# Will this change to a Trainium2 kernel pass its check?

The kernel runs 3 model parts in a row (bertl, olmo1, exaone) on the 8 cores of one Trainium2 chip. It is written with Tile and Bass and kept as a source tree under src/, which a build step joins into one file. The check builds it, runs it in the instruction-level simulator with the race detector on, and compares the outputs with a reference. The source before the change passes.

## The change

~~~diff
--- a/src/bertl/config.py
+++ b/src/bertl/config.py
@@ -1,7 +1,8 @@
 NAMES = "x w_q b_q w_k b_k w_v b_v w_o b_o g_a b_a w_up b_up w_down b_down g_m b_m".split()
 VECTORS = "b_q b_k b_v b_o g_a b_a b_down g_m b_m b_up".split()
 BQ, BK, BV, BO, GA, BA, BD, GM, BM, BU = 0, 2, 4, 6, 14, 22, 30, 38, 46, 54
-VEC_ROWS = 86
+VEC_ROWS = 70
+OWN, PEER = 0, 1
 TOK = 96
 EPS = 0
 def tensors(k):
--- a/src/bertl/ffn.py
+++ b/src/bertl/ffn.py
@@ -1,51 +1,75 @@
 from src.bertl import plan
-from src.bertl.config import BD, BU, TOK
+from src.bertl.config import BD, BU, OWN, PEER, TOK
 from src.common import norms
-from src.common.banks import emptied, hold, keep_warm, work
+from src.common.banks import emptied, filled, hold, keep_warm, work
+from src.common.exchange import PAIR, to_peer
 from src.common.kit import ACT, ALU
 from src.common.stream import fetched, rows_view, slot
-def up(k):
-    for q in range(8):
+def up(k, who):
+    x = k.t[("h1", "h1_peer")[who]]
+    for q in range(4):
         w = rows_view(slot(k, plan.N_UP + q), 8, 512)
         fetched(k, k.pe, plan.N_UP + q)
         for a in range(2):
-            b, r = work(plan.W_UP + 2 * q + a)
+            b, r = work(plan.W_UP + 8 * who + 2 * q + a)
             k.pe.wait_ge(k.free[b], r)
             if q + a == 0:
-                keep_warm(k, b, 10)
-                k.pe.wait_ge(k.sem("b_h1"), 8)
+                start(k, who, b)
             for z in range(2):
                 i = 2 * a + z
                 for m in range(8):
-                    mm = k.pe.matmul(k.bank[b][:, z * TOK : z * TOK + TOK], w[:, m, i * 128 : i * 128 + 128], k.t["h1"][:, m, :], start=m == 0, stop=m == 7)
+                    mm = k.pe.matmul(k.bank[b][:, z * TOK : z * TOK + TOK], w[:, m, i * 128 : i * 128 + 128], x[:, m, :], start=m == 0, stop=m == 7)
             mm.then_inc(k.ready[b])
             k.act.wait_ge(k.ready[b], r + 1)
             for z in range(2):
                 i = 4 * q + 2 * a + z
-                op = k.act.activation(k.t["hid"][:, i, :], k.bank[b][:, z * TOK : z * TOK + TOK], ACT.Gelu_apprx_tanh, bias=k.t["b_vec"][:, BU + i : BU + i + 1])
+                op = k.act.activation(k.t["hid"][:, who, i, :], k.bank[b][:, z * TOK : z * TOK + TOK], ACT.Gelu_apprx_tanh, bias=k.t["b_vec"][:, BU + i : BU + i + 1])
             op.then_inc(k.free[b])
-def down(k):
-    banks = [hold(plan.L_DOWN + z) for z in range(2)]
-    for b, r in banks:
+def start(k, who, b):
+    if who == PEER:
+        k.pe.wait_ge(k.sem("r_b_h1"), PAIR)
+        return
+    keep_warm(k, b, 10)
+    k.pe.wait_ge(k.sem("b_h1"), 8)
+    k.pool.wait_ge(k.sem("b_h1"), 8)
+    to_peer(k, k.t["h1_peer"][:].rearrange("p m c -> p (m c)"), k.t["h1"][:].rearrange("p m c -> p (m c)"), "r_b_h1")
+def down(k, who):
+    uses = [plan.L_DOWN + 2 * (who == OWN) + z for z in range(2)]
+    for u in uses:
+        b, r = hold(u)
         k.pe.wait_ge(k.free[b], r)
-    for q in range(8):
+    for q in range(4):
         w = rows_view(slot(k, plan.N_DOWN + q), 4, 1024)
         fetched(k, k.pe, plan.N_DOWN + q)
         for a in range(2):
-            b, r = work(plan.W_UP + 2 * q + a)
-            k.pe.wait_ge(k.free[b], r + 1)
+            k.pe.wait_ge(*emptied(k, work, plan.W_UP + 8 * who + 2 * q + a))
         for i in range(4):
             for m in range(8):
-                out = k.bank[banks[m // 4][0]][:, m % 4 * TOK : m % 4 * TOK + TOK]
-                mm = k.pe.matmul(out, w[:, i, m * 128 : m * 128 + 128], k.t["hid"][:, 4 * q + i, :], start=q + i + m % 4 == 0,
-                                 stop=q == 7 and i == 3 and m % 4 == 3, skip_group_check=True)
-                if q == 7 and i == 3 and m % 4 == 3:
-                    mm.then_inc(k.ready[banks[m // 4][0]])
-        if q < 7:
+                b, r = hold(uses[m // 4])
+                mm = k.pe.matmul(k.bank[b][:, m % 4 * TOK : m % 4 * TOK + TOK], w[:, i, m * 128 : m * 128 + 128], k.t["hid"][:, who, 4 * q + i, :],
+                                 start=q + i + m % 4 == 0, stop=q == 3 and i == 3 and m % 4 == 3, skip_group_check=True)
+                if q == 3 and i == 3 and m % 4 == 3:
+                    mm.then_inc(k.ready[b])
+        if q < 3 and who == OWN:
             mm.then_inc(k.sem("b_down_read"))
+    (send_part if who == PEER else residual)(k, uses)
+def send_part(k, uses):
+    for z, u in enumerate(uses):
+        b, r = hold(u)
+        engine = (k.act, k.dve)[z]
+        engine.wait_ge(*filled(k, hold, u))
+        dst, src = k.t["y_part"][:, 4 * z : 4 * z + 4, :], k.bank[b][:, : 4 * TOK].rearrange("p (m c) -> p m c", m=4)
+        copy = k.act.copy(dst, src) if z == 0 else k.dve.tensor_copy(dst, src)
+        copy.then_inc(k.free[b])
+        k.pool.wait_ge(*emptied(k, hold, u))
+    to_peer(k, k.t["y_peer"][:].rearrange("p m c -> p (m c)"), k.t["y_part"][:].rearrange("p m c -> p (m c)"), "r_b_y")
     k.dve.wait_ge(k.sem("b_x1n"), 8)
+    k.dve.wait_ge(k.sem("r_b_y"), PAIR)
+    k.dve.tensor_tensor(k.t["x1n"][:], k.t["x1n"][:], k.t["y_peer"][:], ALU.add).then_inc(k.sem("b_x1n"))
+def residual(k, uses):
+    k.dve.wait_ge(k.sem("b_x1n"), 9)
     for m in range(8):
-        b, r = banks[m // 4]
+        b, r = hold(uses[m // 4])
         if m % 4 == 0:
             k.dve.wait_ge(k.ready[b], r + 1)
         op = k.dve.scalar_tensor_tensor(k.t["y"][:, m, :], k.bank[b][:, m % 4 * TOK : m % 4 * TOK + TOK], k.t["b_vec"][:, BD + m : BD + m + 1],
@@ -53,6 +77,6 @@
         op.then_inc(k.free[b] if m % 4 == 3 else k.sem("b_y"))
         if m % 4 == 3:
             k.dve.wait_ge(k.sem("b_y"), m - m // 4)
-            k.dve.wait_ge(*emptied(k, hold, plan.L_DOWN + m // 4))
+            k.dve.wait_ge(*emptied(k, hold, uses[m // 4]))
             norms.add_tiles(k, k.t["y"][:, m - 3 : m + 1, :], k.t["fsum"][:, m // 4, :])
 
--- a/src/bertl/loads.py
+++ b/src/bertl/loads.py
@@ -13,10 +13,10 @@
     out.append(Load([(v[:64], src[:64]), (v[64:], src[64:])], filled(k, work, plan.W_QKV + 6)))
     for i in range(2):
         out.append(block(k, plan.N_O + i, w["w_o"][i * 512 : i * 512 + 512, :], 4, 1024, filled(k, work, plan.W_OUT + 7)))
-    for q in range(8):
-        out.append(block(k, plan.N_UP + q, w["w_up"][:, q * 512 : q * 512 + 512], 8, 512, filled(k, work, plan.W_UP + 2 * q + 1)))
-    for q in range(8):
-        read = (k.sem("b_down_read"), q + 1) if q < 7 else filled(k, hold, plan.L_DOWN + 1)
+    for q in range(4):
+        out.append(block(k, plan.N_UP + q, w["w_up"][:, q * 512 : q * 512 + 512], 8, 512, filled(k, work, plan.W_UP + 8 + 2 * q + 1)))
+    for q in range(4):
+        read = (k.sem("b_down_read"), q + 1) if q < 3 else filled(k, hold, plan.L_DOWN + 3)
         out.append(block(k, plan.N_DOWN + q, w["w_down"][q * 512 : q * 512 + 512, :], 4, 1024, read))
     return out
 def fetch_block_rows(k, pid):
--- a/src/bertl/plan.py
+++ b/src/bertl/plan.py
@@ -14,8 +14,8 @@
 L_MIX = 0
 L_NORM_A = L_MIX + 2
 L_DOWN = L_NORM_A + 2
-L_NORM_M = L_DOWN + 2
+L_NORM_M = L_DOWN + 4
 L_END = L_NORM_M + 2
-N_QK, N_V, N_O, N_UP, N_DOWN = 0, 1, 2, 4, 12
-N_END = N_DOWN + 8
+N_QK, N_V, N_O, N_UP, N_DOWN = 0, 1, 2, 4, 8
+N_END = N_DOWN + 4
 
--- a/src/common/arena.py
+++ b/src/common/arena.py
@@ -9,8 +9,8 @@
     "ones_f": (1248, [128, 128], F32),
     "ones_h": (1760, [128, 2, 128], BF),
     "eps": (2272, [128, 2], F32),
-    "b_vec": (2304, [128, 86], F32),
-    "b_raw": (2656, [86, 128], BF),
+    "b_vec": (2304, [128, 70], F32),
+    "b_raw": (2656, [70, 128], BF),
     "scaled_bq": (2912, [128, 2], F32),
     "y0": (3072, [128, 8, 96], BF),
     "y0_rows": (4608, [96, 1024], BF),
@@ -42,7 +42,10 @@
     "rstd": (38560, [128, 2, 96], F32),
     "h1": (39328, [128, 8, 96], BF),
     "x1n": (40864, [128, 8, 96], F32),
-    "hid": (43936, [128, 32, 96], BF),
+    "hid": (43936, [128, 2, 16, 96], BF),
+    "h1_peer": (10752, [128, 8, 96], BF),
+    "y_peer": (12288, [128, 8, 96], F32),
+    "y_part": (68608, [128, 8, 96], F32),
     "y": (50080, [128, 8, 96], F32),
 }
 OLMO1 = {
@@ -63,8 +66,12 @@
     "trig_raw": (58112, [128, 2, 4, 2, 64], BF),
     "fsum": (60416, [128, 2, 96], F32),
     "stat2": (50688, [128, 3, 8], F32),
-    "part_o": (61440, [128, 2, 2048], BF),
-    "recv_o": (39936, [128, 2, 2048], BF),
+    "part_o0": (16384, [128, 2048], BF),
+    "part_o1": (69632, [128, 2048], BF),
+    "recv_o0": (39936, [128, 2048], BF),
+    "recv_o1": (44032, [128, 2048], BF),
+    "recv_o2": (61440, [128, 2048], BF),
+    "recv_o3": (65536, [128, 2048], BF),
     "ht": (0, [128, 2, 8, 16, 32], BF),
     "hid2": (16384, [128, 8, 256], BF),
     "gate": (20480, [128, 2, 256], F32),
--- a/src/common/exchange.py
+++ b/src/common/exchange.py
@@ -14,6 +14,13 @@
             k.pool.remote_dma(place(arm.logical % CORES), src, remote_sem=k.sem(arrival), local_sem=k.sem("rows_sent"), pid=peer.peer_pid,
                               routing_id=peer.peer_routing_id, dma_engine_mask=peer.peer_dma_mask)
             k.pool.sem_inc(k.sem(arrival), AT_RANK0)
+PAIR = 16
+def to_peer(k, out, src, arrival):
+    for arm in k.pool.switch_core_id(n=128):
+        peer = get_cc_xor_peer_info(arm.logical, 1)
+        assert peer.peer_dma_mask.bit_count() == PAIR
+        k.pool.remote_dma(out, src, remote_sem=k.sem(arrival), local_sem=k.sem("pair_sent"), pid=peer.peer_pid, routing_id=peer.peer_routing_id,
+                          dma_engine_mask=peer.peer_dma_mask)
 def rows_sent(k, sends):
     for arm in k.pool.switch_core_id(n=128):
         peer = route(arm.logical)
--- a/src/common/shards.py
+++ b/src/common/shards.py
@@ -2,6 +2,7 @@
 QUAD = ("core_b", "hbm")
 SPEC = {
     "bertl_w_q": (None, QUAD), "bertl_w_k": (None, QUAD), "bertl_w_v": (None, QUAD),
+    "bertl_w_up": (None, "hbm"), "bertl_b_up": ("hbm",), "bertl_w_down": ("hbm", None),
     "bertl_b_q": (QUAD,), "bertl_b_k": (QUAD,), "bertl_b_v": (QUAD,),
     "olmo1_w_q": (None, ALL), "olmo1_w_k": (None, ALL), "olmo1_w_v": (None, ALL), "olmo1_w_o": (ALL, None),
     "olmo1_w_gate": (None, ALL), "olmo1_w_up": (None, ALL), "olmo1_w_down": (ALL, None),
--- a/src/exaone/keys.py
+++ b/src/exaone/keys.py
@@ -15,9 +15,8 @@
     last.then_inc(k.ready[b])
     engine = (k.act, k.dve)[j % 2]
     engine.wait_ge(k.ready[b], r + 1)
-    if j < 4:
-        for t in (2, 3):
-            engine.wait_ge(k.sem(f"o_mid_sent{t}"), 16)
+    if j in (4, 5):
+        engine.wait_ge(k.sem("o_mid_sent3"), 16)
     dst = k.t["kt"][:, j, :]
     copy = k.act.copy(dst, out) if j % 2 == 0 else k.dve.tensor_copy(dst, out)
     copy.then_inc(k.free[b])
--- a/src/exaone/loads.py
+++ b/src/exaone/loads.py
@@ -14,7 +14,7 @@
         out.append(Load([(v[:, :4], src[:, :4]), (v[:, 4:], src[:, 4:])], release[z]))
     return out
 def keys(k):
-    return cache(k, before.N_KEYS, tensors(k)["k_past"], [filled(k, turn, base("keys", j, ring=1)) for j in (3, 7)])
+    return cache(k, before.N_KEYS, tensors(k)["k_past"], [filled(k, turn, base("keys", j, ring=1)) for j in (3, 5)])
 def weight_loads(k):
     w = tensors(k)
     out = [block(k, plan.N_Q, w["w_q"], 16, 256, None)]
--- a/src/olmo1/gate_up.py
+++ b/src/olmo1/gate_up.py
@@ -27,6 +27,8 @@
     if n >= 2:
         k.act.wait_ge(*emptied(k, work, base("gate", (n - 2) // 8, (n - 2) % 8)))
     k.act.activation(k.t["gate"][:, n % 2, :], ps[:, :256], ACT.Silu).then_inc(k.sem("o_gate"))
+    if n == 0:
+        k.dve.wait_ge(k.sem("o_mid_sent2"), 16)
     k.dve.wait_ge(k.sem("o_gate"), n + 1)
     k.dve.tensor_tensor(k.t["hid2"][:, i, :], k.t["gate"][:, n % 2, :], ps[:, 256:], ALU.mult).then_inc(k.free[b])
 
--- a/src/olmo1/oproj.py
+++ b/src/olmo1/oproj.py
@@ -1,5 +1,5 @@
-from src.common.banks import emptied, filled, hold, work
-from src.common.exchange import ARRIVED, CREDIT, give_credit, scatter
+from src.common.banks import emptied, hold, work
+from src.common.exchange import ARRIVED, scatter
 from src.common.kit import ALU
 from src.common.stream import fetched, rows_view, slot
 from src.olmo1 import plan
@@ -19,7 +19,7 @@
     engine.wait_ge(k.ready[b], r + 1)
     if t >= 2 and n < 2:
         engine.wait_ge(k.sem(f"o_mid_sent{t - 2}"), 16)
-    dst = k.t["part_o"][:, t % 2, n * 512 : n * 512 + 512]
+    dst = k.t[f"part_o{t % 2}"][:, n * 512 : n * 512 + 512]
     copy = k.act.copy(dst, k.bank[b]) if n % 2 == 0 else k.dve.tensor_copy(dst, k.bank[b])
     copy.then_inc(k.free[b])
     if n == 3:
@@ -27,21 +27,16 @@
 def send(k, t):
     for n in range(4):
         k.pool.wait_ge(*emptied(k, work, base("op", t, n)))
-    if t >= 2:
-        k.pool.wait_ge(k.sem(f"r_o_mid_credit{t - 2}"), CREDIT)
-    scatter(k, k.t["recv_o"][:, t % 2, :], k.t["part_o"][:, t % 2, :], f"r_o_mid{t}", "R (S c) f -> S (R c) f", sent=f"o_mid_sent{t}")
+    scatter(k, k.t[f"recv_o{t}"][:], k.t[f"part_o{t % 2}"][:], f"r_o_mid{t}", "R (S c) f -> S (R c) f", sent=f"o_mid_sent{t}")
 def add_up(k, t):
     b, r = work(base("sum", t))
     k.pe.wait_ge(k.sem(f"r_o_mid{t}"), ARRIVED)
     k.pe.wait_ge(k.free[b], r)
     for m in range(16):
-        mm = k.pe.matmul(k.bank[b][:, m * 16 : m * 16 + 16], k.t["recv_o"][:, t % 2, m * 128 : m * 128 + 128], k.tab["sum16"], start=True, stop=True)
+        mm = k.pe.matmul(k.bank[b][:, m * 16 : m * 16 + 16], k.t[f"recv_o{t}"][:, m * 128 : m * 128 + 128], k.tab["sum16"], start=True, stop=True)
     mm.then_inc(k.ready[b])
     k.dve.wait_ge(k.ready[b], r + 1)
     ps = k.bank[b][:, :256].rearrange("p (z m c) -> p z m c", z=2, m=8)
     res = k.t["y0"][:, :, 32 + t * 16 : 48 + t * 16].unsqueeze(1).to_broadcast([128, 2, 8, 16])
     k.dve.tensor_tensor(k.t["x2"][:, :, t * 16 : t * 16 + 16].rearrange("p (z m) c -> p z m c", z=2), ps, res, ALU.add).then_inc(k.free[b])
-    if t < 2:
-        k.pool.wait_ge(*filled(k, work, base("sum", t)))
-        give_credit(k, f"r_o_mid_credit{t}")
 
--- a/src/order.py
+++ b/src/order.py
@@ -10,8 +10,8 @@
     return out + [("mix", 1, 0), ("mix", 1, 1)]
 def ops(t):
     return [("op", t, n) for n in range(4)]
-MIDDLE = attention() + ops(2)[:3] + [("sum", 0)] + ops(2)[3:] + ops(3)[:3] + [("sum", 1)] + ops(3)[3:] + [("mean", 0), ("keys", 4), ("keys", 5), ("scale", 0)]
-MIDDLE += [("sum", 2), ("keys", 6), ("sum", 3), ("mean", 1), ("keys", 7), ("scale", 1)] + [("keys", j) for j in range(4)]
+MIDDLE = attention() + ops(2) + ops(3) + [("sum", 0), ("sum", 1), ("mean", 0), ("keys", 6), ("keys", 7), ("scale", 0)]
+MIDDLE += [("sum", 2), ("keys", 4), ("sum", 3), ("mean", 1), ("keys", 5), ("scale", 1)] + [("keys", j) for j in range(4)]
 G = [[(z, 1, i) for z in ("gate", "up")] for i in range(8)]
 D = [[("down", t, n) for n in range(4)] for t in range(4)]
 LAST = [(z, 0, i) for i in range(8) for z in ("gate", "up")] + D[0] + D[1] + [("red", 0), ("hand_over",)] + G[0] + [("rows", 0)]
--- a/src/schedule.py
+++ b/src/schedule.py
@@ -9,6 +9,7 @@
 from src.bertl import qkv as b_qkv
 from src.bertl import rows as b_rows
 from src.bertl import turn_x as b_turn_x
+from src.bertl.config import OWN, PEER, VEC_ROWS
 from src.bertl.config import VECTORS as B_VECTORS
 from src.bertl.config import tensors as b_tensors
 from src.common import arena, banks, constants, stream
@@ -78,16 +79,14 @@
     b_loads.fetch_own_rows(k, pid)
     stream.issue(k, loads, 2, 10)
     k.sp.wait_ge(k.sem("r_b_mix"), ARRIVED)
-    stream.issue(k, loads, 10, 23)
-    k.sp.wait_ge(k.sem("r_o_n"), ARRIVED)
-    stream.issue(k, loads, 23, 32)
+    stream.issue(k, loads, 10, 26)
     k.sp.wait_ge(k.sem("r_o_h1"), ARRIVED)
-    stream.issue(k, loads, 32, len(loads))
+    stream.issue(k, loads, 26, len(loads))
 def bertl(k):
     constants.make(k)
     b_turn_x.block_positions(k)
     b_qkv.project_qk(k)
-    constants.to_columns(k, k.t["b_raw"], k.t["b_vec"], 86, "b_vec_in", 160, b_plan.T_VEC)
+    constants.to_columns(k, k.t["b_raw"], k.t["b_vec"], VEC_ROWS, "b_vec_in", 160, b_plan.T_VEC)
     b_qkv.project_v(k)
     b_qkv.copy_out(k)
     b_turn_x.own_positions(k)
@@ -99,8 +98,10 @@
     b_oproj.run(k)
     b_norm_a.run(k)
     o_fold.diagonals(k)
-    b_ffn.up(k)
-    b_ffn.down(k)
+    for who in (OWN, PEER):
+        b_ffn.up(k, who)
+    for who in (PEER, OWN):
+        b_ffn.down(k, who)
     b_norm_m.run(k)
 def olmo1(k):
     o_handoff.run(k)
@@ -117,10 +118,11 @@
 STEPS |= {"d3": e_out.ffn_part, "fin": e_out.sum_ffn, "fin_norm": e_final.run, "fin_rows": e_final.rows}
 def end(k):
     k.pool.wait_ge(k.sem("sent"), SENT + 16 * 3)
-    k.pool.wait_ge(k.sem("credits_out"), 64)
+    k.pool.wait_ge(k.sem("credits_out"), 32)
     for t in range(4):
         k.pool.wait_ge(k.sem(f"o_mid_sent{t}"), 16)
         k.pool.wait_ge(k.sem(f"o_sent{t}"), 16)
+    k.pool.wait_ge(k.sem("pair_sent"), 32)
     rows_sent(k, 5)
     k.pool.sem_inc(k.sem("end"), 1)
 
~~~

## Review

The change halves the bertl feed-forward weights per core, adds a pair exchange of h1 and of partial sums, and gives olmo1 separate receive tiles. It places new tiles h1_peer, y_peer, y_part, part_o0, part_o1 and recv_o0 to recv_o3 at fixed offsets. This look reads the arena file to find which other tiles lie at those bytes.

~~~text
$ cat -n src/common/arena.py | sed -n '1,80p'
1	from src.common.kit import BF, F32
2	SLOTS, SLOT = 15, 8192
3	CONST, RING = 0, 11264
4	WORK = RING + SLOTS * SLOT
5	END = WORK + 78592
6	SIZE = {BF: 2, F32: 4}
7	CONSTANTS = {
8	    "tab": (0, [128, 612], BF),
9	    "ones_f": (1248, [128, 128], F32),
10	    "ones_h": (1760, [128, 2, 128], BF),
11	    "eps": (2272, [128, 2], F32),
12	    "b_vec": (2304, [128, 86], F32),
13	    "b_raw": (2656, [86, 128], BF),
14	    "scaled_bq": (2912, [128, 2], F32),
15	    "y0": (3072, [128, 8, 96], BF),
16	    "y0_rows": (4608, [96, 1024], BF),
17	    "trig": (6656, [128, 2, 512], BF),
18	    "o_vec": (8704, [128, 32], F32),
19	    "e_vec": (8832, [128, 32], F32),
20	    "e_gain": (8960, [128, 2], F32),
21	    "turn": (8992, [128, 3, 128], F32),
22	    "mean64": (10528, [128, 128], F32),
23	    "hid3": (11040, [128, 4, 16], BF),
24	    "one_col": (11168, [128, 1], F32),
25	}
26	BERTL = {
27	    "tab_f": (0, [128, 612], F32),
28	    "xb": (2560, [128, 3, 1024], BF),
29	    "xo": (8704, [96, 1024], BF),
30	    "xt": (10752, [128, 8, 384], BF),
31	    "xot": (16896, [128, 8, 96], BF),
32	    "q": (18432, [128, 2, 384], BF),
33	    "k": (19968, [128, 2, 384], BF),
34	    "v": (21504, [128, 3, 256], BF),
35	    "p": (23040, [128, 4, 384], BF),
36	    "pt": (26112, [128, 2, 3, 384], BF),
37	    "stat": (30720, [128, 3, 12], F32),
38	    "mix": (30880, [128, 8, 2, 3, 16], BF),
39	    "mixr": (32416, [128, 8, 96], BF),
40	    "x1": (33952, [128, 8, 96], F32),
41	    "sq": (37024, [128, 8, 96], BF),
42	    "rstd": (38560, [128, 2, 96], F32),
43	    "h1": (39328, [128, 8, 96], BF),
44	    "x1n": (40864, [128, 8, 96], F32),
45	    "hid": (43936, [128, 32, 96], BF),
46	    "y": (50080, [128, 8, 96], F32),
47	}
48	OLMO1 = {
49	    "nt": (0, [128, 8, 8, 64], BF),
50	    "nord": (8192, [128, 8, 512], BF),
51	    "ab": (16384, [128, 2, 2, 512], BF),
52	    "diag_g": (18432, [128, 16, 128], BF),
53	    "q2": (20480, [128, 2, 512], BF),
54	    "k2": (22528, [128, 2, 512], BF),
55	    "v2": (24576, [128, 4, 256], BF),
56	    "p2": (26624, [128, 4, 512], BF),
57	    "pt2": (30720, [128, 2, 1280], BF),
58	    "n0": (53248, [128, 8, 64], F32),
59	    "n0_sq": (55296, [128, 8, 64], BF),
60	    "nb": (56320, [128, 8, 64], BF),
61	    "root2": (50176, [128, 2, 64], F32),
62	    "o_raw": (57856, [32, 128], BF),
63	    "trig_raw": (58112, [128, 2, 4, 2, 64], BF),
64	    "fsum": (60416, [128, 2, 96], F32),
65	    "stat2": (50688, [128, 3, 8], F32),
66	    "part_o": (61440, [128, 2, 2048], BF),
67	    "recv_o": (39936, [128, 2, 2048], BF),
68	    "ht": (0, [128, 2, 8, 16, 32], BF),
69	    "hid2": (16384, [128, 8, 256], BF),
70	    "gate": (20480, [128, 2, 256], F32),
71	    "recv": (22528, [128, 2, 2048], BF),
72	    "part": (30720, [128, 2048], BF),
73	    "x2": (35840, [128, 16, 64], F32),
74	    "c2": (53248, [128, 2, 16, 32], F32),
75	    "sq2": (57344, [128, 2, 16, 32], BF),
76	    "hb": (59392, [128, 2, 16, 32], BF),
77	    "mix2": (48128, [128, 2, 512], BF),
78	    "y1t": (51200, [128, 4, 16, 16], BF),
79	    "rows0": (53248, [128, 2048], BF),
80	    "rows1": (57344, [128, 2048], BF),
~~~

The arena showed diag_g at 18432 to 22528, part_o at 61440 and mix2 at 48128. The printed lines stopped at 80. This look asks which exaone tiles lie at 61440 to 73728 and how the arena handles overlapping tiles.

~~~text
$ cat -n src/common/arena.py | sed -n '81,134p'
81	    "rows2": (0, [128, 2048], BF),
82	    "rows3": (4096, [128, 2048], BF),
83	    "kt": (61440, [128, 8, 1024], BF),
84	    "ones_g": (77824, [128, 128], F32),
85	}
86	EXAONE = {
87	    "dup": (61440, [128, 2, 3, 128], F32),
88	    "cs_raw": (64512, [1, 2, 32], BF),
89	    "cs": (64640, [1, 2, 128], F32),
90	    "e_raw": (65664, [32, 128], BF),
91	    "gain_raw": (65920, [2, 2, 64], BF),
92	    "turn_sin": (66176, [128, 3, 128], F32),
93	    "x3e": (39936, [128, 8, 256], BF),
94	    "o3e": (44032, [128, 8, 256], BF),
95	    "qf": (48128, [128, 3, 16], F32),
96	    "qf_sq": (48320, [128, 48], F32),
97	    "root3": (48512, [128, 2, 48], F32),
98	    "qr": (48896, [128, 5, 16], BF),
99	    "qp": (49056, [128, 8, 4, 16], BF),
100	    "stat3": (50688, [64, 8], F32),
101	    "prod": (50816, [64, 4, 16], F32),
102	    "vn": (51072, [16, 64], BF),
103	    "d3e": (61440, [128, 8, 256], BF),
104	    "p3": (65536, [64, 1024], BF),
105	    "pt3": (67584, [128, 8, 64], BF),
106	    "diag": (68608, [64, 16, 64], F32),
107	    "mix3": (72704, [64, 64], F32),
108	    "mix3e": (72960, [64, 4, 64], BF),
109	    "mt3": (73472, [128, 2, 16], BF),
110	    "sq3": (73536, [128, 16, 16], F32),
111	    "part3": (74560, [128, 16], F32),
112	    "t3": (74624, [128, 16, 16], F32),
113	    "x31": (75648, [128, 16, 16], F32),
114	    "x31b": (76672, [128, 16, 16], BF),
115	    "o3m": (77184, [128, 256], BF),
116	    "d3m": (65536, [128, 256], BF),
117	    "y2": (66048, [128, 16, 16], BF),
118	    "y2_rows": (68608, [16, 2048], BF),
119	    "gate3": (78336, [128, 4, 16], F32),
120	    "one_row": (67712, [1, 128], F32),
121	}
122	def place(k):
123	    nc = k.nc
124	    base = (nc.sbuf_base + 31) // 32 * 32
125	    slab = nc.alloc_sbuf_tensor("slab", [128, END // 4], F32)
126	    areas = [(CONST, RING, CONSTANTS), (WORK, END, BERTL), (WORK, END, OLMO1), (WORK, END, EXAONE)]
127	    areas.append((RING, WORK, {f"slot{i}": (i * SLOT, [128, SLOT // 2], BF) for i in range(SLOTS)}))
128	    for start, end, plan in areas:
129	        for name, (at, shape, dtype) in plan.items():
130	            size = SIZE[dtype]
131	            for n in shape[1:]:
132	                size *= n
133	            assert start + at + size <= end, name
134	            k.t[name] = nc.alloc_sbuf_tensor_at(name, shape, dtype, offset=base + start + at)
~~~

Exaone's dup, cs, e_raw, turn_sin and one_row lie in 61440 to 68224, where recv_o2 and recv_o3 now receive remote data; all areas but constants and slots share WORK with no overlap check. In which order does schedule.py run the setup, the exchanges and the loads?

~~~text
$ cat -n src/schedule.py | sed -n '30,109p'
30	from src.olmo1 import handoff as o_handoff
31	from src.olmo1 import loads as o_loads
32	from src.olmo1 import norm_m as o_norm_m
33	from src.olmo1 import oproj as o_oproj
34	from src.olmo1 import plan as o_plan
35	from src.olmo1 import qkv as o_qkv
36	from src.olmo1 import reduce as o_reduce
37	from src.olmo1 import trig as o_trig
38	from src.olmo1.config import tensors as o_tensors
39	from src.order import ORDER
40	def run(tc, ins, outs):
41	    k = Kit(tc, ins, outs)
42	    nc = tc.nc
43	    arena.place(k)
44	    banks.place(k)
45	    pid = k.sp.partition_id()
46	    k.dram["y0"] = nc.dram_tensor("y0_rows_dram", [768, 1024], BF)
47	    rows = [k.t[f"rows{t}"] for t in range(4)]
48	    done = {(k.sem("r_y0"), AT_RANK0): [k.dram["y0"][:, :]], (k.sem("y0_own"), 16): [k.dram["y0"][:, :]], (k.sem("y2_done"), 1): [k.t["y2_rows"][:]]}
49	    for t in range(4):
50	        done[k.sem(f"r_y1_{t}"), AT_RANK0] = [rows[t][:]]
51	    rest = [t[:] for n, t in k.t.items() if n != "y2_rows"]
52	    with tc.tile_critical(name="layers", done=done | {(k.sem("end"), 1): rest + [k.psum[:]]}):
53	        body(k, pid)
54	    for arm in tc.SwitchCoreId([mybir.EngineType.SP], n=128):
55	        if arm.logical % CORES == 0:
56	            nc.sync.dma_start(out=outs[0][:, :], in_=k.dram["y0"][:, :])
57	            for t in range(4):
58	                if t == 3:
59	                    nc.sync.dma_start(out=outs[2][:, :], in_=k.t["y2_rows"][:])
60	                nc.sync.dma_start(out=outs[1][t * 128 : t * 128 + 128, :], in_=rows[t][:])
61	def body(k, pid):
62	    constants.fetch(k)
63	    constants.fetch_rows(k, k.act, k.t["b_raw"], [b_tensors(k)[n] for n in B_VECTORS], "b_vec_in")
64	    k.pool.wait_ge(k.sem("full1"), 32)
65	    constants.fetch_rows(k, k.pool, k.t["o_raw"], [o_tensors(k)[n] for n in ("g_a", "g_m")], "o_vec_in")
66	    o_loads.fetch_small(k)
67	    e_loads.fetch_small(k)
68	    loads = b_loads.weight_loads(k) + o_loads.weight_loads(k, e_loads.keys(k)) + e_loads.weight_loads(k)
69	    stream_loads(k, loads, pid)
70	    bertl(k)
71	    olmo1(k)
72	    for step in ORDER:
73	        STEPS[step[0]](k, *step[1:])
74	    end(k)
75	def stream_loads(k, loads, pid):
76	    b_loads.fetch_block_rows(k, pid)
77	    stream.issue(k, loads, 0, 2)
78	    b_loads.fetch_own_rows(k, pid)
79	    stream.issue(k, loads, 2, 10)
80	    k.sp.wait_ge(k.sem("r_b_mix"), ARRIVED)
81	    stream.issue(k, loads, 10, 23)
82	    k.sp.wait_ge(k.sem("r_o_n"), ARRIVED)
83	    stream.issue(k, loads, 23, 32)
84	    k.sp.wait_ge(k.sem("r_o_h1"), ARRIVED)
85	    stream.issue(k, loads, 32, len(loads))
86	def bertl(k):
87	    constants.make(k)
88	    b_turn_x.block_positions(k)
89	    b_qkv.project_qk(k)
90	    constants.to_columns(k, k.t["b_raw"], k.t["b_vec"], 86, "b_vec_in", 160, b_plan.T_VEC)
91	    b_qkv.project_v(k)
92	    b_qkv.copy_out(k)
93	    b_turn_x.own_positions(k)
94	    b_attention.run(k)
95	    b_oproj.exchange(k)
96	    constants.to_columns(k, k.t["o_raw"], k.t["o_vec"], 32, "o_vec_in", 32, o_plan.T_VEC)
97	    o_trig.run(k)
98	    e_setup.run(k)
99	    b_oproj.run(k)
100	    b_norm_a.run(k)
101	    o_fold.diagonals(k)
102	    b_ffn.up(k)
103	    b_ffn.down(k)
104	    b_norm_m.run(k)
105	def olmo1(k):
106	    o_handoff.run(k)
107	    b_rows.run(k)
108	    o_fold.run(k)
109	    o_qkv.run(k)
~~~

Schedule.py ran setup at line 98, o-projection of bertl at 99, and loads behind r_b_mix, r_o_n and r_o_h1 at lines 80 to 85; the change drops the r_o_n wait on SP. How do slots, loads and rounds map in stream.py?

~~~text
$ cat -n src/common/stream.py | sed -n '1,20p'
1	from src.common.arena import SLOTS
2	class Load:
3	    def __init__(self, pieces, release):
4	        self.pieces, self.release = pieces, release
5	def slot(k, n):
6	    return k.t[f"slot{n % SLOTS}"]
7	def fetched(k, engine, n):
8	    engine.wait_ge(k.sem(f"full{n % SLOTS}"), 32 * (n // SLOTS + 1))
9	def rows_view(s, rows, cols):
10	    return s[:, : rows * cols].rearrange("p (m n) -> p m n", m=rows)
11	def block(k, n, source, rows, cols, release):
12	    v, src = rows_view(slot(k, n), rows, cols), source.rearrange("(m p) n -> p m n", p=128)
13	    half = rows // 2
14	    return Load([(v[:, :half], src[:, :half]), (v[:, half:], src[:, half:])], release)
15	def issue(k, loads, first, last):
16	    for n in range(first, last):
17	        if n >= SLOTS:
18	            k.sp.wait_ge(*loads[n - SLOTS].release)
19	        for view, src in loads[n].pieces:
20	            k.sp.dma_start(out=view, in_=src).then_inc(k.sem(f"full{n % SLOTS}"), 16)
~~~

Stream.py gave slot n modulo 15 and release by load n-15. This look asks how work, hold, filled and emptied in banks.py assign PSUM banks and rounds, since L_DOWN now spans four hold uses.

~~~text
$ cat -n src/common/banks.py | sed -n '1,24p'
1	from src.common.kit import BF, F32
2	WORK, TURN, HOLD = (0, 1, 2, 3), (4, 5), (6, 7)
3	def work(u):
4	    return WORK[u % 4], u // 4
5	def turn(u):
6	    return TURN[u % 2], u // 2
7	def hold(u):
8	    return HOLD[u % 2], u // 2
9	def place(k):
10	    k.psum = k.nc.alloc_psum_tensor("psum", [128, 4096], F32)
11	    k.bank = [k.psum[:, b * 512 : b * 512 + 512] for b in range(8)]
12	    k.ready = [k.sem(f"ready{b}") for b in range(8)]
13	    k.free = [k.sem(f"free{b}") for b in range(8)]
14	def half_words(k, b):
15	    return k.bank[b].bitcast(BF)
16	def keep_warm(k, b, n):
17	    for _ in range(n):
18	        k.pe.matmul(k.bank[b], k.tab["ident"], k.t["tab"][:, :512], start=True, stop=True)
19	def filled(k, ring, u):
20	    b, r = ring(u)
21	    return k.ready[b], r + 1
22	def emptied(k, ring, u):
23	    b, r = ring(u)
24	    return k.free[b], r + 1
~~~

Banks.py gave hold banks 6 and 7. What values do N_QKV, N_KEYS and the others take in olmo1's plan file?

~~~text
$ grep -rnE '^(N|W|L|T)_[A-Z, _]+ =|^[A-Z_, ]+=|^from|^def|base\(' src/olmo1/plan.py
1:from src.bertl import plan as before
2:W_FOLD = before.W_END
3:W_QKV = W_FOLD + 12
4:QKV_ORDER = "q0 k0 rq0 q1 rk0 k1 rq1 v0 rk1 v1 v2 v3".split()
5:W_END = W_QKV + len(QKV_ORDER)
6:T_VEC = before.T_NEXT
7:T_TRIG = T_VEC + 1
8:T_END = before.T_END
9:L_NORM = before.L_END
10:L_END = L_NORM + 2
11:N_QKV = before.N_END
12:N_KEYS = N_QKV + 3
13:N_O = N_KEYS + 2
14:N_GU = N_O + 1
15:N_DOWN = N_GU + 8
16:N_END = N_DOWN + 4
17:NTH = 2
~~~

With the new plan the numbers run QKV 12 to 14, KEYS 15 and 16, O 17, GU 18 to 25, DOWN 26 to 29, so loads ahead of r_o_h1 cover the steps before scale. For the pair exchange, h1_peer and y_peer take bytes 10752 to 15360, which lie inside both xt and nord: does the handoff read or write nt and nord?

~~~text
$ cat -n src/olmo1/handoff.py | sed -n '1,21p'
1	from src.common import norms
2	from src.common.banks import emptied, hold
3	from src.common.exchange import gather
4	from src.common.kit import ALU, over_tiles
5	from src.olmo1 import plan
6	from src.olmo1.config import EPS, TOK
7	def run(k):
8	    y0, n0, root = k.t["y0"][:, :, 32:96], k.t["n0"], k.t["root2"]
9	    ones = k.t["ones_h"][:, 0, :]
10	    k.pe.wait_ge(k.sem("b_y0"), 8)
11	    b, r = hold(plan.L_NORM)
12	    k.pe.wait_ge(k.free[b], r)
13	    for m in range(8):
14	        mm = k.pe.matmul(k.bank[b][:, :TOK], ones, y0[:, m, :], start=m == 0, stop=m == 7)
15	    mm.then_inc(k.ready[b])
16	    norms.center(k, y0, n0[:], 8, TOK, plan.L_NORM)
17	    norms.deviation(k, n0[:], k.t["n0_sq"][:], root, ones, k.t["eps"][:, EPS : EPS + 1], 8, TOK, plan.L_NORM + 1, plan.NTH, emptied(k, hold, plan.L_NORM))
18	    k.dve.wait_ge(k.sem("rooted"), plan.NTH + 1)
19	    k.dve.tensor_tensor(k.t["nb"][:], n0[:], over_tiles(root[:, 1, :], 8), ALU.mult).then_inc(k.sem("o_nb"))
20	    k.pool.wait_ge(k.sem("o_nb"), 1)
21	    gather(k, k.t["nt"][:].rearrange("p s m c -> p s (m c)"), k.t["nb"][:].rearrange("p m c -> p (m c)"), "r_o_n", "R p f -> S p R f")
~~~

Handoff.py gathers into nt under r_o_n and does not name nord; xt lies at the bytes of h1_peer and y_peer too. Which exchange in bertl's oproj.py stands between the xt reads on one core and the partner's h1 send?

~~~text
$ cat -n src/bertl/oproj.py | sed -n '1,32p'
1	from src.bertl import plan
2	from src.bertl.config import BO, TOK
3	from src.common import norms
4	from src.common.banks import emptied, hold, keep_warm, work
5	from src.common.exchange import ARRIVED, scatter
6	from src.common.kit import ALU
7	from src.common.stream import fetched, rows_view, slot
8	def exchange(k):
9	    for j in range(2):
10	        b, r = hold(plan.L_MIX + j)
11	        k.pool.wait_ge(k.free[b], r + 1)
12	    scatter(k, k.t["mixr"][:], k.t["mix"][:].rearrange("p s j t c -> p s (j t c)"), "r_b_mix", "R p S f -> S p R f", first=True)
13	def run(k):
14	    mixr = k.t["mixr"][:].rearrange("p (b g) (j c) -> p b g j c", b=2, j=2)
15	    for i in range(2):
16	        fetched(k, k.pe, plan.N_O + i)
17	    for m in range(8):
18	        b, r = work(plan.W_OUT + m)
19	        k.pe.wait_ge(k.free[b], r)
20	        if m == 0:
21	            keep_warm(k, b, 2)
22	            k.pe.wait_ge(k.sem("r_b_mix"), ARRIVED)
23	        for kk in range(8):
24	            w = rows_view(slot(k, plan.N_O + kk // 4), 4, 1024)
25	            mm = k.pe.matmul(k.bank[b][:, :TOK], w[:, kk % 4, m * 128 : m * 128 + 128], mixr[:, :, kk // 2, kk % 2, :], start=kk == 0, stop=kk == 7)
26	        mm.then_inc(k.ready[b])
27	        k.dve.wait_ge(k.ready[b], r + 1)
28	        k.dve.scalar_tensor_tensor(k.t["x1"][:, m, :], k.bank[b][:, :TOK], k.t["b_vec"][:, BO + m : BO + m + 1], k.t["xot"][:, m, :], ALU.add, ALU.add).then_inc(k.free[b])
29	        if m % 4 == 3:
30	            for i in range(m - 3, m + 1):
31	                k.dve.wait_ge(*emptied(k, work, plan.W_OUT + i))
32	            norms.add_tiles(k, k.t["x1"][:, m - 3 : m + 1, :], k.t["fsum"][:, m // 4, :])
~~~

The mix scatter is waited on by PE before x1, and nt is the target of the r_o_n gather. For the shared bytes it matters which source lines touch some of the tiles placed in 61440 to 73728 or at ab, diag_g and nord; which lines are these over the whole of src/?

~~~text
$ grep -rnE '"(ab|diag_g|nord|xt|kt|one_row|e_raw|gain_raw|cs_raw|dup|diag|p3|pt3|mix3|y2_rows)"\]|b_x1n|credit' src
src/olmo1/down.py:32:        k.pool.wait_ge(k.sem(f"r_o_credit{t - 2}"), CREDIT)
src/olmo1/reduce.py:2:from src.common.exchange import ARRIVED, give_credit, to_rank0
src/olmo1/reduce.py:17:        give_credit(k, f"r_o_credit{t}")
src/olmo1/fold.py:9:        k.dve.tensor_scalar(k.t["diag_g"][:, i, :], k.tab["ident"], k.t["o_vec"][:, GA + i : GA + i + 1], None, ALU.mult).then_inc(k.sem("o_diag"))
src/olmo1/fold.py:21:                k.pe.matmul(out, k.t["diag_g"][:, m, :], w[:, m, :], start=True, stop=False)
src/olmo1/fold.py:22:                mm = k.pe.matmul(out, k.t["diag_g"][:, 8 + m, :], w[:, 8 + m, :], start=False, stop=True)
src/olmo1/qkv.py:41:        op = k.dve.tensor_tensor(k.t["ab"][:, i % 2, z, :], k.bank[b][:], k.t["trig"][:, z, :], ALU.mult)
src/olmo1/qkv.py:46:    k.pe.matmul(k.bank[b][:], k.tab["ident"], k.t["ab"][:, i % 2, 0, :], start=True, stop=False)
src/olmo1/qkv.py:47:    k.pe.matmul(k.bank[b][:], k.tab["rot128"], k.t["ab"][:, i % 2, 1, :], start=False, stop=True).then_inc(k.ready[b])
src/olmo1/qkv.py:53:        k.dve.tensor_copy(k.t["nord"][:, m, :].rearrange("p (t s c) -> p t s c", t=4, s=8), nat[:, m]).then_inc(k.sem("o_nord"))
src/olmo1/qkv.py:58:        mm = k.pe.matmul(k.bank[b][:, :256], k.t["nord"][:, m, t * 128 : t * 128 + 128], w[:, m, :], start=m == 0, stop=m == 7)
src/olmo1/oproj.py:2:from src.common.exchange import ARRIVED, CREDIT, give_credit, scatter
src/olmo1/oproj.py:31:        k.pool.wait_ge(k.sem(f"r_o_mid_credit{t - 2}"), CREDIT)
src/olmo1/oproj.py:46:        give_credit(k, f"r_o_mid_credit{t}")
src/bertl/norm_a.py:22:        k.pool.tensor_scalar(k.t["x1n"][:, m, :], x1[:, m, :], g, b, ALU.mult, ALU.add).then_inc(k.sem("b_x1n"))
src/bertl/turn_x.py:14:        src, dst = out.rearrange("p (m c) -> p m c", m=8), k.t["xt"][:, :, t * 128 : t * 128 + 128]
src/bertl/ffn.py:46:    k.dve.wait_ge(k.sem("b_x1n"), 8)
src/bertl/qkv.py:8:    xt = k.t["xt"]
src/bertl/qkv.py:24:    xt, wv = k.t["xt"], rows_view(slot(k, plan.N_V), 8, 256)
src/schedule.py:48:    done = {(k.sem("r_y0"), AT_RANK0): [k.dram["y0"][:, :]], (k.sem("y0_own"), 16): [k.dram["y0"][:, :]], (k.sem("y2_done"), 1): [k.t["y2_rows"][:]]}
src/schedule.py:51:    rest = [t[:] for n, t in k.t.items() if n != "y2_rows"]
src/schedule.py:59:                    nc.sync.dma_start(out=outs[2][:, :], in_=k.t["y2_rows"][:])
src/schedule.py:120:    k.pool.wait_ge(k.sem("credits_out"), 64)
src/common/constants.py:16:    k.dve.memset(k.t["one_row"][:], 1.0)
src/common/exchange.py:27:def give_credit(k, credit):
src/common/exchange.py:28:    return k.pool.remote_sem_update_broadcast(k.sem(credit), k.sem("credits_out"), replica_group_size=8)
src/exaone/final.py:21:        out, src = k.t["y2_rows"][:, z * 1024 : z * 1024 + 1024], half_words(k, b)[:16, :]
src/exaone/values.py:20:            mm = k.pe.matmul(k.bank[b][:64, :], k.t["pt3"][:, a, :], v[:, :, a, :], start=a == 0, stop=a == 7)
src/exaone/values.py:22:    diag, own = k.t["diag"], k.tab["same_b"][:64, :]
src/exaone/values.py:29:    k.dve.tensor_reduce(k.t["mix3"][:], diag[:].rearrange("p b d -> p d b"), X, ALU.add).then_inc(k.sem("e_mix"))
src/exaone/values.py:33:    k.dve.scalar_tensor_tensor(k.t["mix3"][:], k.bank[b][:64, :64], col(k, NEW), k.t["mix3"][:], ALU.mult, ALU.add).then_inc(k.free[b])
src/exaone/values.py:36:    k.dve.scalar_tensor_tensor(k.t["mix3e"][:], over_tiles(k.t["mix3"][:], 4), col(k, INV), over_tokens(k.tab["same_h"][:64, :], 64), ALU.mult, ALU.mult).then_inc(k.sem("e_mix"))
src/exaone/setup.py:13:    k.pe.transpose(out[:, :32], k.t["e_raw"][:], k.tab["ident"][:32, :32])
src/exaone/setup.py:14:    k.pe.transpose(out[:, 32:34], k.t["gain_raw"][:].rearrange("r a d -> r (a d)"), k.tab["ident"][:2, :2]).then_inc(k.ready[b])
src/exaone/setup.py:24:        k.dve.tensor_copy(cs[:, :, z * 32 : z * 32 + 32], k.t["cs_raw"][:]).then_inc(done)
src/exaone/setup.py:27:    k.pe.matmul(ps[:, :256], k.t["one_row"][:], cs[:].rearrange("o z d -> o (z d)"), start=True, stop=True).then_inc(k.ready[b])
src/exaone/setup.py:29:    k.dve.tensor_tensor(k.t["turn"][:], k.t["dup"][:, 0], over_tiles(ps[:, :128], 3), ALU.mult)
src/exaone/setup.py:30:    k.dve.tensor_tensor(k.t["turn_sin"][:], k.t["dup"][:, 1], over_tiles(ps[:, 128:256], 3), ALU.mult).then_inc(k.free[b])
src/exaone/loads.py:35:    k.pool.dma_start(out=k.t["dup"][:], in_=table[:, 128:].rearrange("p (a w c) -> p a w c", a=2, w=3)).then_inc(small, 16)
src/exaone/loads.py:37:        k.pool.dma_start(out=k.t["cs_raw"][0:1, z, :], in_=w[n][0:1, :]).then_inc(small, 16)
(47 lines in all)
~~~

Over src/, ab and diag_g are read by PE lines ahead of the op steps, x1n is written by pool in norm_a.py line 22. The setup.py lines showed PE and DVE as its engines, ahead of bertl norm_m in the program. Which slot does keys use per j?

~~~text
$ cat -n src/exaone/keys.py | sed -n '1,23p'
1	from src.common.banks import half_words, turn
2	from src.common.stream import fetched, slot
3	from src.olmo1 import plan as before
4	from src.order import base
5	def run(k, j):
6	    z, u = j // 4, base("keys", j, ring=1)
7	    b, r = turn(u)
8	    s = slot(k, before.N_KEYS + z).rearrange("p (b a d) -> p b a d", b=8, a=8)
9	    out = half_words(k, b)
10	    fetched(k, k.pe, before.N_KEYS + z)
11	    k.pe.wait_ge(k.free[b], r)
12	    for half in range(2):
13	        for a in range(8):
14	            last = k.pe.transpose(out[half * 64 : half * 64 + 64, a * 128 : a * 128 + 128], s[:, j % 4 * 2 + half, a, :], k.tab["ident"])
15	    last.then_inc(k.ready[b])
16	    engine = (k.act, k.dve)[j % 2]
17	    engine.wait_ge(k.ready[b], r + 1)
18	    if j < 4:
19	        for t in (2, 3):
20	            engine.wait_ge(k.sem(f"o_mid_sent{t}"), 16)
21	    dst = k.t["kt"][:, j, :]
22	    copy = k.act.copy(dst, out) if j % 2 == 0 else k.dve.tensor_copy(dst, out)
23	    copy.then_inc(k.free[b])
~~~

The hid2 tile overlays part_o0, and one wait for o_mid_sent2 at n equal 0 guards it. Which engine writes hid2?

~~~text
$ cat -n src/olmo1/gate_up.py | sed -n '1,31p'
1	from src.common.banks import emptied, work
2	from src.common.exchange import ARRIVED
3	from src.common.kit import ACT, ALU
4	from src.common.stream import fetched, rows_view, slot
5	from src.olmo1 import plan
6	from src.order import base
7	def gate(k, half, i):
8	    b, r = work(base("gate", half, i))
9	    k.pe.wait_ge(k.free[b], r)
10	    if i == 0:
11	        k.pe.wait_ge(k.sem(f"r_o_h{half}"), ARRIVED)
12	    project(k, half, i, 0, k.bank[b])
13	def project(k, half, i, z, ps):
14	    x = k.t["ht"][:, half].rearrange("p s m (t c) -> p m t s c", t=2)
15	    n = plan.N_GU + i // 2 * 2 + z
16	    fetched(k, k.pe, n)
17	    w = rows_view(slot(k, n), 16, 256)
18	    for m in range(16):
19	        mm = k.pe.matmul(ps[:, z * 256 : z * 256 + 256], w[:, m, i % 2 * 128 : i % 2 * 128 + 128], x[:, m], start=m == 0, stop=m == 15)
20	    return mm
21	def up(k, half, i):
22	    b, r = work(base("gate", half, i))
23	    ps = k.bank[b]
24	    project(k, half, i, 1, ps).then_inc(k.ready[b])
25	    n = half * 8 + i
26	    k.act.wait_ge(k.ready[b], r + 1)
27	    if n >= 2:
28	        k.act.wait_ge(*emptied(k, work, base("gate", (n - 2) // 8, (n - 2) % 8)))
29	    k.act.activation(k.t["gate"][:, n % 2, :], ps[:, :256], ACT.Silu).then_inc(k.sem("o_gate"))
30	    k.dve.wait_ge(k.sem("o_gate"), n + 1)
31	    k.dve.tensor_tensor(k.t["hid2"][:, i, :], k.t["gate"][:, n % 2, :], ps[:, 256:], ALU.mult).then_inc(k.free[b])
~~~

Gate_up.py shows hid2's writers: hid2 is written by dve behind the new wait. Which places in src/ use L_DOWN, W_UP, r_o_n or SMALL?

~~~text
$ grep -rnE 'L_DOWN|W_UP|N_UP|b_down_read|r_o_n|b_h1|SMALL|b_y"|o_mid|part_o|recv_o|shards|SPEC|VEC_ROWS' src
src/olmo1/config.py:3:VEC_ROWS = 32
src/olmo1/handoff.py:21:    gather(k, k.t["nt"][:].rearrange("p s m c -> p s (m c)"), k.t["nb"][:].rearrange("p m c -> p (m c)"), "r_o_n", "R p f -> S p R f")
src/olmo1/qkv.py:14:    k.pe.wait_ge(k.sem("r_o_n"), ARRIVED)
src/olmo1/qkv.py:17:    k.dve.wait_ge(k.sem("r_o_n"), ARRIVED)
src/olmo1/oproj.py:21:        engine.wait_ge(k.sem(f"o_mid_sent{t - 2}"), 16)
src/olmo1/oproj.py:22:    dst = k.t["part_o"][:, t % 2, n * 512 : n * 512 + 512]
src/olmo1/oproj.py:31:        k.pool.wait_ge(k.sem(f"r_o_mid_credit{t - 2}"), CREDIT)
src/olmo1/oproj.py:32:    scatter(k, k.t["recv_o"][:, t % 2, :], k.t["part_o"][:, t % 2, :], f"r_o_mid{t}", "R (S c) f -> S (R c) f", sent=f"o_mid_sent{t}")
src/olmo1/oproj.py:35:    k.pe.wait_ge(k.sem(f"r_o_mid{t}"), ARRIVED)
src/olmo1/oproj.py:38:        mm = k.pe.matmul(k.bank[b][:, m * 16 : m * 16 + 16], k.t["recv_o"][:, t % 2, m * 128 : m * 128 + 128], k.tab["sum16"], start=True, stop=True)
src/olmo1/oproj.py:46:        give_credit(k, f"r_o_mid_credit{t}")
src/main.py:1:from src.common.shards import SPEC
src/main.py:4:    return dict(SPEC)
src/bertl/config.py:4:VEC_ROWS = 86
src/bertl/norm_a.py:19:            k.dve.tensor_scalar(k.t["h1"][:, m, :], x1[:, m, :], g, b, ALU.mult, ALU.add).then_inc(k.sem("b_h1"))
src/bertl/norm_a.py:21:            k.act.activation(k.t["h1"][:, m, :], x1[:, m, :], ACT.Identity, bias=b, scale=g).then_inc(k.sem("b_h1"))
src/bertl/rows.py:17:    k.pool.wait_ge(k.sem("r_o_n"), ARRIVED)
src/bertl/plan.py:5:W_UP = W_OUT + 8
src/bertl/plan.py:6:W_END = W_UP + 16
src/bertl/plan.py:16:L_DOWN = L_NORM_A + 2
src/bertl/plan.py:17:L_NORM_M = L_DOWN + 2
src/bertl/plan.py:19:N_QK, N_V, N_O, N_UP, N_DOWN = 0, 1, 2, 4, 12
src/bertl/ffn.py:9:        w = rows_view(slot(k, plan.N_UP + q), 8, 512)
src/bertl/ffn.py:10:        fetched(k, k.pe, plan.N_UP + q)
src/bertl/ffn.py:12:            b, r = work(plan.W_UP + 2 * q + a)
src/bertl/ffn.py:16:                k.pe.wait_ge(k.sem("b_h1"), 8)
src/bertl/ffn.py:28:    banks = [hold(plan.L_DOWN + z) for z in range(2)]
src/bertl/ffn.py:35:            b, r = work(plan.W_UP + 2 * q + a)
src/bertl/ffn.py:45:            mm.then_inc(k.sem("b_down_read"))
src/bertl/ffn.py:53:        op.then_inc(k.free[b] if m % 4 == 3 else k.sem("b_y"))
src/bertl/ffn.py:55:            k.dve.wait_ge(k.sem("b_y"), m - m // 4)
src/bertl/ffn.py:56:            k.dve.wait_ge(*emptied(k, hold, plan.L_DOWN + m // 4))
src/bertl/loads.py:17:        out.append(block(k, plan.N_UP + q, w["w_up"][:, q * 512 : q * 512 + 512], 8, 512, filled(k, work, plan.W_UP + 2 * q + 1)))
src/bertl/loads.py:19:        read = (k.sem("b_down_read"), q + 1) if q < 7 else filled(k, hold, plan.L_DOWN + 1)
src/schedule.py:82:    k.sp.wait_ge(k.sem("r_o_n"), ARRIVED)
src/schedule.py:122:        k.pool.wait_ge(k.sem(f"o_mid_sent{t}"), 16)
src/common/arena.py:66:    "part_o": (61440, [128, 2, 2048], BF),
src/common/arena.py:67:    "recv_o": (39936, [128, 2, 2048], BF),
src/common/shards.py:3:SPEC = {
src/exaone/setup.py:4:from src.exaone.loads import SMALL
(44 lines in all)
~~~

That grep printed 40 of its 44 matching lines. How logical cores map to physical ones was not read, so the mask count behind PAIR stays open. Does the changed kernel pass the check?

## Verdict

1. The change halves bertl's feed-forward weights by hbm, swaps h1 and partial sums between ranks r and r xor 1, and gives olmo1 four receive tiles instead of credits.
2. h1_peer and y_peer (10752 to 15360) overlay xt, which ends at 16896. The partner's h1 follows r_b_mix (bertl/oproj.py 10 to 22), sent after this core's mix. The later nord copy follows r_o_n (olmo1/qkv.py 17).
3. recv_o2 and recv_o3 (61440 to 69632) overlay setup tiles and y_part. Credits ordered reuse before. Now each sender passes r_o_n (qkv.py 14), which needs this core's handoff, and setup's PE and DVE work stands ahead of it. kt 0 to 3 follow sum 3 on PE.
4. part_o1 (69632 to 73728) equals kt 4 and 5; their copies wait for o_mid_sent3. part_o0 equals hid2, guarded by o_mid_sent2 on dve; ab and diag_g are read by PE before op.
5. Hold uses: PEER has 4 and 5, OWN 6 and 7, so rounds 2 and 3 of banks 6 and 7. b_x1n reaches 8 from pool, then 9 from DVE.
6. Loads 12 to 25 precede r_o_h1 and include QKV, KEYS and O; the last key of the second load is 5, matching its release.
7. The weightiest open point is the mask count of 16 for a pair: logical to physical mapping was not read. The assertion likely holds. The exaone readers of kt were also not opened.

Forecast: passes.

## The check

~~~text
tile_stack_bertl_olmo1_exaone.py: 47 modules, 1787 lines
Relative error of output 0 in the simulator: 2.945e-03
Relative error of output 1 in the simulator: 5.687e-03
Relative error of output 2 in the simulator: 8.551e-03
1 passed
~~~

## What the pass rests on

The check passed, which does not show the reason, and the mask count of 16 held at the build. Which waits on o_mid_sent and on the r_b arrivals stand in src/ now, and on which engines?

~~~text
$ grep -rnE 'o_mid_sent|r_b_h1|r_b_y"|pair_sent|"r_o_mid|r_o_mid\{' src
src/olmo1/gate_up.py:31:        k.dve.wait_ge(k.sem("o_mid_sent2"), 16)
src/olmo1/oproj.py:21:        engine.wait_ge(k.sem(f"o_mid_sent{t - 2}"), 16)
src/olmo1/oproj.py:30:    scatter(k, k.t[f"recv_o{t}"][:], k.t[f"part_o{t % 2}"][:], f"r_o_mid{t}", "R (S c) f -> S (R c) f", sent=f"o_mid_sent{t}")
src/olmo1/oproj.py:33:    k.pe.wait_ge(k.sem(f"r_o_mid{t}"), ARRIVED)
src/bertl/ffn.py:30:        k.pe.wait_ge(k.sem("r_b_h1"), PAIR)
src/bertl/ffn.py:35:    to_peer(k, k.t["h1_peer"][:].rearrange("p m c -> p (m c)"), k.t["h1"][:].rearrange("p m c -> p (m c)"), "r_b_h1")
src/bertl/ffn.py:65:    to_peer(k, k.t["y_peer"][:].rearrange("p m c -> p (m c)"), k.t["y_part"][:].rearrange("p m c -> p (m c)"), "r_b_y")
src/bertl/ffn.py:67:    k.dve.wait_ge(k.sem("r_b_y"), PAIR)
src/schedule.py:123:        k.pool.wait_ge(k.sem(f"o_mid_sent{t}"), 16)
src/schedule.py:125:    k.pool.wait_ge(k.sem("pair_sent"), 32)
src/common/exchange.py:22:        k.pool.remote_dma(out, src, remote_sem=k.sem(arrival), local_sem=k.sem("pair_sent"), pid=peer.peer_pid, routing_id=peer.peer_routing_id,
src/exaone/keys.py:19:        engine.wait_ge(k.sem("o_mid_sent3"), 16)
~~~

The waits list shows what guards part_o0, part_o1 and the peer tiles. What exactly does the changed keys.py hold around the wait for o_mid_sent3, ahead of the copies into kt?

~~~text
$ cat -n src/exaone/keys.py | sed -n '5,22p'
5	def run(k, j):
6	    z, u = j // 4, base("keys", j, ring=1)
7	    b, r = turn(u)
8	    s = slot(k, before.N_KEYS + z).rearrange("p (b a d) -> p b a d", b=8, a=8)
9	    out = half_words(k, b)
10	    fetched(k, k.pe, before.N_KEYS + z)
11	    k.pe.wait_ge(k.free[b], r)
12	    for half in range(2):
13	        for a in range(8):
14	            last = k.pe.transpose(out[half * 64 : half * 64 + 64, a * 128 : a * 128 + 128], s[:, j % 4 * 2 + half, a, :], k.tab["ident"])
15	    last.then_inc(k.ready[b])
16	    engine = (k.act, k.dve)[j % 2]
17	    engine.wait_ge(k.ready[b], r + 1)
18	    if j in (4, 5):
19	        engine.wait_ge(k.sem("o_mid_sent3"), 16)
20	    dst = k.t["kt"][:, j, :]
21	    copy = k.act.copy(dst, out) if j % 2 == 0 else k.dve.tensor_copy(dst, out)
22	    copy.then_inc(k.free[b])
~~~

Keys.py now holds one o_mid_sent wait, at line 19 for keys 4 and 5, before the copy. In the changed oproj.py, what does the send of t equal 3 read?

~~~text
$ cat -n src/olmo1/oproj.py | sed -n '1,42p'
1	from src.common.banks import emptied, hold, work
2	from src.common.exchange import ARRIVED, scatter
3	from src.common.kit import ALU
4	from src.common.stream import fetched, rows_view, slot
5	from src.olmo1 import plan
6	from src.order import base
7	def run(k, t, n):
8	    b, r = work(base("op", t, n))
9	    if n == 0:
10	        fetched(k, k.pe, plan.N_O)
11	        for j in range(2):
12	            k.pe.wait_ge(*emptied(k, hold, base("mix", t // 2, j, ring=2)))
13	    k.pe.wait_ge(k.free[b], r)
14	    w = rows_view(slot(k, plan.N_O), 2, 2048)
15	    for j in range(2):
16	        mm = k.pe.matmul(k.bank[b], k.t["mix2"][:, j, t * 128 : t * 128 + 128], w[:, j, n * 512 : n * 512 + 512], start=j == 0, stop=j == 1)
17	    mm.then_inc(k.ready[b])
18	    engine = (k.act, k.dve)[n % 2]
19	    engine.wait_ge(k.ready[b], r + 1)
20	    if t >= 2 and n < 2:
21	        engine.wait_ge(k.sem(f"o_mid_sent{t - 2}"), 16)
22	    dst = k.t[f"part_o{t % 2}"][:, n * 512 : n * 512 + 512]
23	    copy = k.act.copy(dst, k.bank[b]) if n % 2 == 0 else k.dve.tensor_copy(dst, k.bank[b])
24	    copy.then_inc(k.free[b])
25	    if n == 3:
26	        send(k, t)
27	def send(k, t):
28	    for n in range(4):
29	        k.pool.wait_ge(*emptied(k, work, base("op", t, n)))
30	    scatter(k, k.t[f"recv_o{t}"][:], k.t[f"part_o{t % 2}"][:], f"r_o_mid{t}", "R (S c) f -> S (R c) f", sent=f"o_mid_sent{t}")
31	def add_up(k, t):
32	    b, r = work(base("sum", t))
33	    k.pe.wait_ge(k.sem(f"r_o_mid{t}"), ARRIVED)
34	    k.pe.wait_ge(k.free[b], r)
35	    for m in range(16):
36	        mm = k.pe.matmul(k.bank[b][:, m * 16 : m * 16 + 16], k.t[f"recv_o{t}"][:, m * 128 : m * 128 + 128], k.tab["sum16"], start=True, stop=True)
37	    mm.then_inc(k.ready[b])
38	    k.dve.wait_ge(k.ready[b], r + 1)
39	    ps = k.bank[b][:, :256].rearrange("p (z m c) -> p z m c", z=2, m=8)
40	    res = k.t["y0"][:, :, 32 + t * 16 : 48 + t * 16].unsqueeze(1).to_broadcast([128, 2, 8, 16])
41	    k.dve.tensor_tensor(k.t["x2"][:, :, t * 16 : t * 16 + 16].rearrange("p (z m) c -> p z m c", z=2), ps, res, ALU.add).then_inc(k.free[b])
~~~

In oproj.py the send of t 3 reads part_o1. What do mean and scale wait for in olmo1's norm_m.py?

~~~text
$ grep -rnE 'def |wait_ge|k\.(act|dve|pool|pe)\.|gather' src/olmo1/norm_m.py
3:from src.common.exchange import gather
8:def mean(k, half):
11:        k.dve.wait_ge(*emptied(k, work, base("sum", t)))
15:def scale(k, half):
19:    k.dve.wait_ge(k.sem("squared"), plan.NTH + 2 + half)
20:    k.dve.tensor_tensor(c, c, over_tokens(k.t["o_vec"][:, GM : GM + 16], 32), ALU.mult).then_inc(k.sem("o_normed"))
21:    k.dve.wait_ge(k.sem("rooted"), plan.NTH + 2 + half)
22:    k.dve.wait_ge(k.sem("o_normed"), half + 1)
23:    k.dve.tensor_tensor(k.t["hb"][:, half], c, over_tiles(root[:, 1, :32], 16), ALU.mult).then_inc(k.sem("o_hb"))
24:    k.pool.wait_ge(k.sem("o_hb"), half + 1)
25:    gather(k, k.t["ht"][:, half].rearrange("p s m c -> p s (m c)"), k.t["hb"][:, half].rearrange("p m c -> p (m c)"), f"r_o_h{half}", "R p f -> S p R f")
~~~

The printed norm_m.py lines show dve waiting for sums and norms and pool for o_hb; those lines hold no wait on o_mid_sent3. Does the wait at keys.py line 19 carry the reuse of part_o1's bytes by kt rows 4 and 5?

The wait for o_mid_sent3 at keys.py line 19 guards part_o1 (69632 to 73728 in the work area) against the copies into kt rows 4 and 5, at 61440 plus 4 and 5 times 2048. The send of t equal 3 on pool reads part_o1. Keys 4 follows sum 2 and precedes sum 3 on PE, and the copy by act has no other order after that send in the lines read. Without the wait, the copy of key 4 should race with the outgoing DMA read, and key 5 likewise.

~~~diff
--- a/src/exaone/keys.py
+++ b/src/exaone/keys.py
@@ -15,8 +15,6 @@
     last.then_inc(k.ready[b])
     engine = (k.act, k.dve)[j % 2]
     engine.wait_ge(k.ready[b], r + 1)
-    if j in (4, 5):
-        engine.wait_ge(k.sem("o_mid_sent3"), 16)
     dst = k.t["kt"][:, j, :]
     copy = k.act.copy(dst, out) if j % 2 == 0 else k.dve.tensor_copy(dst, out)
     copy.then_inc(k.free[b])
~~~

The check should fail with a data race: the race detector likely reports a RaceCondition between the write of kt row 4 or 5 in keys.py and the DMA read of part_o1 in the scatter of oproj.py.

~~~text
tile_stack_bertl_olmo1_exaone.py: 47 modules, 1785 lines
E   concourse.bass_interp.WorkerRaceCondition: Worker process crashed during simulation: 1 (exit code 1), 2 (exit code 1), 4 (exit code 1), 5 (exit code 1), 6 (exit code 1), 7 (exit code 1), 8 (exit code 1)
E   Worker 1 raised bass_rust.RaceCondition: Single-core race (core 0)
E   WRITE(timed_kernel/kt_172) without proper synchronization with prior op READ(timed_kernel/part_o1_152) that updates o_mid_sent3 to 16, but this WRITE only waited on o_mid_sent3 >= 0. The prior op reads the source of core 0's remote-DMA group 7: 7 of 8 directions arrived; core 0 semaphore 185: arrival value 2, this WRITE is ordered after 0; core 6 semaphore 185: arrival value 4, this WRITE is ordered after 0; core 1 semaphore 185: arrival value 4, this WRITE is ordered after 0; core 3 semaphore 185: arrival value 4, this WRITE is ordered after 0; core 4 semaphore 185: arrival value 4, this WRITE is ordered after 0; core 5 semaphore 185: arrival value 4, this WRITE is ordered after 0; core 7 semaphore 185: arrival value 4, this WRITE is ordered after 0 (semaphore values counted in increments since the start of the program).
E   Prior Instruction I-3180 :  PL RemoteDMABroadcastHostgenTriggerAnt wait:S[free3]>=23 out=[dt.bfloat16@timed_kernel/recv_o3_156_set:[[2048, 128], [1, 2048]]] in=[dt.bfloat16@timed_kernel/part_o1_152_set:[[2048, 128], [1, 2048]]] contiguous_bytes=4096 remote_sem=185 remote_sem_name=r_o_mid3 local_sem_update=SyncUpdate(sync_type='semaphore', id=186, ant_name='o_mid_sent3', update_mode='sem-add-imm', update_value=16, update_reg=None) src_stride_d=4194304 src_stride_i=262144 src_stride_j=0 dst_stride_s=4194304 dst_stride_i=262144 dst_stride_j=0 dim_i=16 dim_j=1 dst_shared=False cce=0 cce_dtype=0 replica_group_size=8 port_peer_only=False  layer=timed_kernel
E   Current Instruction I-3339 : ACT TensorCopy wait:S[ready5]>=16 out=[dt.bfloat16@timed_kernel/kt_172_set+4096:[[8192, 128], [1, 1024]]] in=[dt.bfloat16@psum_set+5120:[[8192, 128], [1, 1024]]]  update:S[free5]++1 layer=timed_kernel
E   Prior READ AP: PhysicalAccessPattern(ap=[[2048, 16], [1, 2048]], offset=0, dtype=dt.bfloat16, dynamic_ap_info=None, memref='timed_kernel/part_o1_152', memsetref='timed_kernel/part_o1_152_set', shape_register=None, bass_ap=None)
E   Current WRITE AP: PhysicalAccessPattern(ap=[[8192, 128], [1, 1024]], offset=4096, dtype=dt.bfloat16, dynamic_ap_info=None, memref='timed_kernel/kt_172', memsetref='timed_kernel/kt_172_set', shape_register=None, bass_ap=None)
E   Shadow view of prior READ:1291
E   Shadow view of current WRITE:1589
E   Prior Instruction Traceback:
E     File "test_sim_stack_bertl_olmo1_exaone.py", line 1161, in test_tile_stack_bertl_olmo1_exaone
E       _rtest()
E     File "test_sim_stack_bertl_olmo1_exaone.py", line 867, in test_tile_stack_bertl_olmo1_exaone
E       _ret = tile_stack_bertl_olmo1_exaone_kernel(tc, ins, outs)
E     File "src/main.py:6, in tile_stack_bertl_olmo1_exaone_kernel
E       schedule__run(tc, ins, outs)
E     File "src/schedule.py:54, in schedule__run
E       schedule__body(k, pid)
E     File "src/schedule.py:74, in schedule__body
E       schedule__STEPS[step[0]](k, *step[1:])
E     File "src/olmo1/oproj.py:26, in olmo1_oproj__run
E       olmo1_oproj__send(k, t)
E     File "src/olmo1/oproj.py:30, in olmo1_oproj__send
E       common_exchange__scatter(k, k.t[f"recv_o{t}"][:], k.t[f"part_o{t % 2}"][:], f"r_o_mid{t}", "R (S c) f -> S (R c) f", sent=f"o_mid_sent{t}")
E     File "src/common/exchange.py:30, in common_exchange__scatter
E       return k.pool.remote_dma_broadcast_einops(out, src, remote_sem=k.sem(arrival), local_sem=k.sem(sent), rearrange=pattern,
E     File "concourse/bass.py", line 830, in remote_dma_broadcast_einops
E   Current Instruction Traceback:
E     File "test_sim_stack_bertl_olmo1_exaone.py", line 1161, in test_tile_stack_bertl_olmo1_exaone
E       _rtest()
E     File "test_sim_stack_bertl_olmo1_exaone.py", line 867, in test_tile_stack_bertl_olmo1_exaone
E       _ret = tile_stack_bertl_olmo1_exaone_kernel(tc, ins, outs)
E     File "src/main.py:6, in tile_stack_bertl_olmo1_exaone_kernel
E       schedule__run(tc, ins, outs)
E     File "src/schedule.py:54, in schedule__run
E       schedule__body(k, pid)
E     File "src/schedule.py:74, in schedule__body
E       schedule__STEPS[step[0]](k, *step[1:])
E     File "src/exaone/keys.py:19, in exaone_keys__run
E       copy = k.act.copy(dst, out) if j % 2 == 0 else k.dve.tensor_copy(dst, out)
E   caused by RuntimeError: in instruction I-3339: OpDebugInfo(OpDebugInfoData { op_name: None, tensorizer_id: None, filename: Some("tile_stack_bertl_olmo1_exaone.py"), lineno: Some(1090), bass_funcname: Some("exaone_keys__run"), kernel_name: Some("test_tile_stack_bertl_olmo1_exaone:timed_kernel"), 
E   (The other workers' errors are in this exception's `raised`, and on stderr.)
1 failed
~~~

## Why

In the changed arena.py, part_o1 and rows 4 and 5 of kt hold the same bytes. Pool's scatter in oproj.py line 30 reads part_o1 for t equal 3, and keys.py line 19 makes the copies of keys 4 and 5 wait for o_mid_sent3 to reach 16. With that wait the check passed; with it removed, worker 1 raised RaceCondition: ACT's write to kt at offset 4096, which is row 4, was unordered with the scatter's read of part_o1. The runs do not isolate key 5, the r_b_h1 and r_b_y arrivals, the dropped credits or the o_mid_sent2 wait before hid2. Before the change and in the passing version, copies into kt rows sharing bytes with a part_o send source waited for o_mid_sent3; the version lacking that wait failed.

Read before the verdict: src/common/arena.py:1-80, src/common/arena.py:81-134, src/schedule.py:30-109, src/common/stream.py:1-20, src/common/banks.py:1-24, src/olmo1/handoff.py:1-21, src/bertl/oproj.py:1-32, src/exaone/keys.py:1-23, src/olmo1/gate_up.py:1-31.
